# Will this change to a Trainium2 kernel pass its check?

The kernel runs 3 model parts in a row (ditxl, bertb, codegen350) on the 8 cores of one Trainium2 chip. It is written with Tile and Bass and kept as a source tree under src/, which a build step joins into one file. The check builds it, runs it in the instruction-level simulator with the race detector on, and compares the outputs with a reference. The source before the change passes.

## The change

~~~diff
--- a/src/codegen350/rot.py
+++ b/src/codegen350/rot.py
@@ -10,19 +10,19 @@
     t, s, dve = k.t, k.s, k.dve
     for out, value in (
         (t.c_rot4[:], 0.0), (t.c_row[:, 0, :], 1.0), (t.c_row[:, 1, :], 0.0), (t.c_one[:], 1.0), (t.c_hrow[:, 0, 0:64], 1.0), (t.c_hrow[:, 1, 64:128], 1.0),
-        (t.c_hrow[:, 0, 64:128], 0.0), (t.c_hrow[:, 1, 0:64], 0.0), (t.c_p[:], 0.0),
+        (t.c_hrow[:, 0, 64:128], 0.0), (t.c_hrow[:, 1, 0:64], 0.0),
     ):
         dve.memset(out, value).then_inc(s.cr_dve, 1)
 def rotation(k, bank):
     t, s, dve, pe = k.t, k.s, k.dve, k.pe
     dve.wait_ge(s.rows_c, 48)
-    dve.wait_ge(s.cr_dve, 11)
+    dve.wait_ge(s.cr_dve, 10)
     for h in range(2):
         for odd in range(2):
             at = slice(64 * h + odd, 64 * h + 32, 2)
             dve.tensor_copy(t.c_row[:, 0, at], t.c_cs[:, 0, :]).then_inc(s.cr_dve, 1)
             dve.tensor_scalar(t.c_row[:, 1, at], t.c_cs[:, 1, :], -1.0 if odd else 1.0, None, ALU.mult).then_inc(s.cr_dve, 1)
-    pe.wait_ge(s.cr_dve, 19)
+    pe.wait_ge(s.cr_dve, 18)
     ps = k.bank(bank)[:, 0:2]
     for i in range(2):
         last = pe.matmul(ps[:, i : i + 1], t.c_row[:, i, :], t.c_one[:], start=True, stop=True)
@@ -32,14 +32,15 @@
     dve.tensor_copy(t.c_csc[:], ps).then_inc(s.cr_dve, 1)
     dve.tensor_copy(t.c_swap[:, :, 0], pairs[:, :, 1]).then_inc(s.cr_dve, 1)
     dve.tensor_copy(t.c_swap[:, :, 1], pairs[:, :, 0]).then_inc(s.cr_dve, 1)
+    dve.wait_ge(s.cr_dve, 21)
+    dve.tensor_scalar(t.c_swap[:], t.c_swap[:], t.c_csc[:, 1:2], None, ALU.mult).then_inc(s.cr_dve, 1)
     dve.wait_ge(s.cr_dve, 22)
-    dve.tensor_scalar(t.c_swap[:], t.c_swap[:], t.c_csc[:, 1:2], None, ALU.mult).then_inc(s.cr_dve, 1)
-    dve.wait_ge(s.cr_dve, 23)
     swapped = t.c_swap[:].rearrange("p a two -> p (a two)")
     dve.scalar_tensor_tensor(t.c_rot[:], t.ident[:], t.c_csc[:, 0:1], swapped, ALU.mult, ALU.add).then_inc(s.cr_dve, 1)
-    dve.wait_ge(s.cr_dve, 24)
+    dve.wait_ge(s.cr_dve, 23)
     for i in range(4):
         h, r = i // 2, i % 2
         dve.tensor_copy(t.c_rot4[:, i, 64 * r : 64 * r + 64], t.c_rot[:, 64 * h : 64 * h + 64]).then_inc(s.cr_dve, 1)
-COLUMNS, ROT = 20, 28
+    dve.memset(t.c_p[:], 0.0).then_inc(s.cr_dve, 1)
+COLUMNS, ROT = 19, 28
 
--- a/src/ditxl/up.py
+++ b/src/ditxl/up.py
@@ -20,13 +20,14 @@
     t, s, act, n = k.t, k.s, k.act, c.CHUNKS[m]
     act.wait_ge(s.up_pe, 5 * u + m + 1)
     act.activation(t.d_hid[:n, m, :], k.bank(bank)[:n, :384], ACT.Gelu_apprx_tanh, bias=t.d_cols[:n, c.B_UP + m : c.B_UP + m + 1]).then_inc(s.up_act, 1)
-def late(k, m, bank):
+def late(k, m, bank, first=0, last_chunk=c.KC):
     t, s, pe, n = k.t, k.s, k.pe, c.CHUNKS[m]
     if m == 0:
         for p in range(c.PIECES):
             pe.wait_ge(getattr(s, f"x_h2_1{p}"), exchange.RECV)
         k.act.wait_ge(s.dn_pe, 9)
-    for j in range(c.KC):
+    for j in range(first, last_chunk):
         last = pe.matmul(k.bank(bank)[:n, :384], t.d_wup[:, j, 128 * m : 128 * m + n], t.d_h2a1[:, :, j, :], start=j == 0, stop=j == c.KC - 1)
-    last.then_inc(s.up_pe, 1)
+    if last_chunk == c.KC:
+        last.then_inc(s.up_pe, 1)
 
--- a/src/schedule.py
+++ b/src/schedule.py
@@ -60,20 +60,20 @@
     keys.turns(k, 0, (0, 4, 5))
     keys.turned(k, k.pe, 3)
     boproj.project(k)
-    up.late(k, 4, 2)
+    up.late(k, 4, 2, 0, 4)
     boproj.ln_start(k)
+    up.late(k, 4, 2, 4)
+    boproj.ln_end(k)
     k.pe.wait_ge(k.s.up_act, 8)
-    keys.turns(k, 3, (3,))
-    boproj.ln_end(k)
+    warm(k, 3, 3)
+    rot.ranks(k), rot.masks(k)
     k.act.preload_act_table(ACT.Gelu_apprx_tanh)
     up.gelu(k, 1, 3, 1), up.gelu(k, 1, 4, 2)
-    keys.turned(k, k.pe, 4)
     ff.up(k), ff.residual(k)
     k.act.preload_act_table_set("natural_log_exp_and_others")
-    keys.turns(k, 4, (6, 7))
+    keys.turns(k, 3, (6, 7))
     ff.down(k)
-    rot.ranks(k), rot.masks(k)
-    keys.turned(k, k.pe, 6)
+    keys.turned(k, k.pe, 5)
     ff.ln_start(k)
     down.down(k, 1, 0, 2)
     ff.ln_end(k)
@@ -84,13 +84,13 @@
     rot.rotation(k, 5)
     k.pe.wait_ge(k.s.bd_act, 5)
     k.pe.wait_ge(k.s.ro_act, 1)
-    keys.turns(k, 6, (6, 7, 0))
+    keys.turns(k, 5, (6, 7, 0))
     k.pe.wait_ge(k.s.ro_act, 2)
-    keys.turns(k, 9, (4,))
+    keys.turns(k, 8, (4,))
     k.pe.wait_ge(k.s.cr_dve, rot.COLUMNS)
-    keys.turns(k, 10, (5,))
-    keys.turned(k, k.pe, 9)
-    keys.turns(k, 11, (6,))
+    keys.turns(k, 9, (5,))
+    keys.turned(k, k.pe, 7)
+    keys.turns(k, 10, (6, 7))
     keys.turned(k, k.pe, 12)
     down.residual(k, 1)
 def codegen350(k):
--- a/src/stream_order.py
+++ b/src/stream_order.py
@@ -12,13 +12,13 @@
     g.rows(k)
     g.keys(k, 2)
     wait(s.x_mix0, RECV)
-    b.up(k, 0)
+    b.up(k, 0), b.up(k, 1)
     wait(s.at_pv, 2)
     wait(s.x_h2_02, RECV)
-    b.up(k, 1)
+    b.up(k, 2)
     wait(s.x_hand1, RECV)
     wait(s.op_pe, 10)
-    b.up(k, 2), b.up(k, 3), g.keys(k, 3), b.down(k, 0), g.keys(k, 0)
+    b.up(k, 3), g.keys(k, 3), b.down(k, 0), g.keys(k, 0)
     wait(s.x_bmix, RECV)
     b.down(k, 1), b.down(k, 2)
     wait(s.rd_pe, 3)
@@ -27,9 +27,8 @@
     g.qkv(k)
     wait(s.up_pe, 10)
     g.keys(k, 1)
-    wait(s.bu_pe, 3)
+    wait(s.x_hand_c, RECV)
     g.ff(k)
-    wait(s.x_hand_c, RECV)
     wait(s.bd_pe, 2)
     for i in range(4):
         g.values(k, i)
~~~

## Review

The change touches rot.py, up.py, schedule.py and stream_order.py. What does the current schedule.py order on each engine around the edited lines?

~~~text
$ cat -n src/schedule.py | sed -n '1,80p'
1	from concourse import mybir
2	from src.bertb import ff, qkv as bqkv
3	from src.bertb import heads as bheads
4	from src.bertb import oproj as boproj
5	from src.bertb import out as bout
6	from src.codegen350 import ff as cff
7	from src.codegen350 import keys, rot, scores
8	from src.codegen350 import qkv as cqkv
9	from src import stream_order as stream
10	from src.codegen350.load import COUNTS
11	from src.plan import FIRST, LOADED, SECOND, SUM
12	from src.common import exchange, setup
13	from src.common.warm import warm
14	from src.ditxl import columns, down, heads, ln1, load, mod, oproj, out, own, qkv, up
15	BF, ACT = mybir.dt.bfloat16, mybir.ActivationFunctionType
16	def first_vectors(k):
17	    mod.silu(k)
18	    load.short_rows(k)
19	    columns.first_biases(k, 6)
20	    mod.first(k, 7)
21	    load.late_rows(k)
22	def start(k):
23	    k.act.preload_act_table_set("exp_and_others")
24	    setup.constants(k)
25	    load.early(k)
26	    qkv.fixed(k)
27	    mod.cond(k, 7)
28	    k.act.preload_act_table_set("natural_log_exp_and_others")
29	    ln1.ln1(k, lambda: first_vectors(k), lambda: mod.first_total(k, 7))
30	    mod.apply_first(k)
31	def ditxl(k):
32	    heads.run(k)
33	    oproj.send_mix(k)
34	    mod.second_total(k, 4)
35	    own.own_rows(k, 4)
36	    bqkv.columns(k, 4)
37	    oproj.project(k, 0), oproj.ln2_start(k, 0), oproj.ln2_end(k, 0), oproj.send_h2(k, 0)
38	    oproj.project(k, 1)
39	    up.up(k, 0)
40	    oproj.ln2_start(k, 1)
41	    up.up(k, 1)
42	    oproj.ln2_end(k, 1), oproj.send_h2(k, 1)
43	    k.act.preload_act_table(ACT.Gelu_apprx_tanh)
44	    up.up(k, 2)
45	    bqkv.fixed(k)
46	    down.residual(k, 0)
47	    down.down(k, 0, 0, 6)
48	    down.down(k, 0, 6, 9)
49	    down.total(k, 0, 0), bqkv.hand_over(k, 0)
50	    down.total(k, 0, 1), bqkv.hand_over(k, 1)
51	    for m in range(3):
52	        up.late(k, m, m + 1), up.gelu(k, 1, m, m + 1)
53	    k.act.preload_act_table_set("natural_log_exp_and_others")
54	def bertb(k):
55	    bqkv.products(k), bqkv.empty(k)
56	    bheads.run(k, lambda: (down.total(k, 0, 2), boproj.residual(k)))
57	    boproj.send_mix(k, 8)
58	    up.late(k, 3, 1)
59	    k.pe.wait_ge(k.s.at_mix, 8)
60	    keys.turns(k, 0, (0, 4, 5))
61	    keys.turned(k, k.pe, 3)
62	    boproj.project(k)
63	    up.late(k, 4, 2)
64	    boproj.ln_start(k)
65	    k.pe.wait_ge(k.s.up_act, 8)
66	    keys.turns(k, 3, (3,))
67	    boproj.ln_end(k)
68	    k.act.preload_act_table(ACT.Gelu_apprx_tanh)
69	    up.gelu(k, 1, 3, 1), up.gelu(k, 1, 4, 2)
70	    keys.turned(k, k.pe, 4)
71	    ff.up(k), ff.residual(k)
72	    k.act.preload_act_table_set("natural_log_exp_and_others")
73	    keys.turns(k, 4, (6, 7))
74	    ff.down(k)
75	    rot.ranks(k), rot.masks(k)
76	    keys.turned(k, k.pe, 6)
77	    ff.ln_start(k)
78	    down.down(k, 1, 0, 2)
79	    ff.ln_end(k)
80	    cqkv.hand_over(k)
~~~

The edit to rot.py moves one memset and shifts the counts of cr_dve. Which increments and waits of cr_dve does rot.py hold before the change?

~~~text
$ cat -n src/codegen350/rot.py | sed -n '1,60p'
1	from src.common.kernel import ALU
2	from src.codegen350 import config as c
3	def ranks(k):
4	    t, s, dve = k.t, k.s, k.dve
5	    for arm in dve.switch_core_id(n=128):
6	        one = 1.0 if arm.logical % 8 == 0 else 0.0
7	        dve.memset(t.c_first[:], one).then_inc(s.cr_dve, 1)
8	        dve.memset(t.c_fr[:], one).then_inc(s.cr_dve, 1)
9	def masks(k):
10	    t, s, dve = k.t, k.s, k.dve
11	    for out, value in (
12	        (t.c_rot4[:], 0.0), (t.c_row[:, 0, :], 1.0), (t.c_row[:, 1, :], 0.0), (t.c_one[:], 1.0), (t.c_hrow[:, 0, 0:64], 1.0), (t.c_hrow[:, 1, 64:128], 1.0),
13	        (t.c_hrow[:, 0, 64:128], 0.0), (t.c_hrow[:, 1, 0:64], 0.0), (t.c_p[:], 0.0),
14	    ):
15	        dve.memset(out, value).then_inc(s.cr_dve, 1)
16	def rotation(k, bank):
17	    t, s, dve, pe = k.t, k.s, k.dve, k.pe
18	    dve.wait_ge(s.rows_c, 48)
19	    dve.wait_ge(s.cr_dve, 11)
20	    for h in range(2):
21	        for odd in range(2):
22	            at = slice(64 * h + odd, 64 * h + 32, 2)
23	            dve.tensor_copy(t.c_row[:, 0, at], t.c_cs[:, 0, :]).then_inc(s.cr_dve, 1)
24	            dve.tensor_scalar(t.c_row[:, 1, at], t.c_cs[:, 1, :], -1.0 if odd else 1.0, None, ALU.mult).then_inc(s.cr_dve, 1)
25	    pe.wait_ge(s.cr_dve, 19)
26	    ps = k.bank(bank)[:, 0:2]
27	    for i in range(2):
28	        last = pe.matmul(ps[:, i : i + 1], t.c_row[:, i, :], t.c_one[:], start=True, stop=True)
29	    last.then_inc(s.cr_pe, 1)
30	    pairs = t.ident[:].rearrange("p (a two) -> p a two", two=2)
31	    dve.wait_ge(s.cr_pe, 1)
32	    dve.tensor_copy(t.c_csc[:], ps).then_inc(s.cr_dve, 1)
33	    dve.tensor_copy(t.c_swap[:, :, 0], pairs[:, :, 1]).then_inc(s.cr_dve, 1)
34	    dve.tensor_copy(t.c_swap[:, :, 1], pairs[:, :, 0]).then_inc(s.cr_dve, 1)
35	    dve.wait_ge(s.cr_dve, 22)
36	    dve.tensor_scalar(t.c_swap[:], t.c_swap[:], t.c_csc[:, 1:2], None, ALU.mult).then_inc(s.cr_dve, 1)
37	    dve.wait_ge(s.cr_dve, 23)
38	    swapped = t.c_swap[:].rearrange("p a two -> p (a two)")
39	    dve.scalar_tensor_tensor(t.c_rot[:], t.ident[:], t.c_csc[:, 0:1], swapped, ALU.mult, ALU.add).then_inc(s.cr_dve, 1)
40	    dve.wait_ge(s.cr_dve, 24)
41	    for i in range(4):
42	        h, r = i // 2, i % 2
43	        dve.tensor_copy(t.c_rot4[:, i, 64 * r : 64 * r + 64], t.c_rot[:, 64 * h : 64 * h + 64]).then_inc(s.cr_dve, 1)
44	COLUMNS, ROT = 20, 28
~~~

Which files does src/ hold?

~~~text
$ wc -l src/*
    1 src/NAME
   12 src/bertb/config.py
   63 src/bertb/ff.py
   19 src/bertb/heads.py
   30 src/bertb/load.py
   44 src/bertb/oproj.py
   15 src/bertb/out.py
   34 src/bertb/plan.py
   70 src/bertb/qkv.py
  206 src/build.py
    8 src/codegen350/config.py
   60 src/codegen350/ff.py
   34 src/codegen350/keys.py
   25 src/codegen350/load.py
   38 src/codegen350/plan.py
   59 src/codegen350/qkv.py
   44 src/codegen350/rot.py
   84 src/codegen350/scores.py
   27 src/common/arena.py
  127 src/common/attn.py
   30 src/common/exchange.py
   18 src/common/kernel.py
   46 src/common/norm_t.py
   14 src/common/sems.py
   15 src/common/setup.py
   14 src/common/stream.py
    4 src/common/warm.py
   24 src/ditxl/columns.py
   14 src/ditxl/config.py
   54 src/ditxl/down.py
   31 src/ditxl/heads.py
   42 src/ditxl/ln1.py
   48 src/ditxl/load.py
   96 src/ditxl/mod.py
   60 src/ditxl/oproj.py
   17 src/ditxl/out.py
   16 src/ditxl/own.py
   53 src/ditxl/plan.py
   66 src/ditxl/qkv.py
   21 src/ditxl/stats.py
   31 src/ditxl/up.py
   27 src/main.py
   49 src/plan.py
  157 src/schedule.py
   37 src/stream_order.py
 1984 total
~~~

rot.py line 15 gives 8 masks after the change, with the two of ranks making the 10 of the new wait, and the final total stays 28. How do keys.turns and keys.turned count and choose banks, given that turn 3 moves from bank 3 to bank 6, after ff.up?

~~~text
$ cat -n src/codegen350/keys.py | sed -n '1,34p'
1	from src.common.kernel import BF
2	from src.common.stream import RING
3	from src.codegen350 import config as c
4	GROUPS = c.B // c.GROUP
5	def tile(k, b):
6	    t = k.t
7	    return (t.c_k0, t.c_k1, t.c_k2, t.c_k3)[b // c.PIECE], b % c.PIECE
8	def key_t(k, b):
9	    v, i = tile(k, b)
10	    return v[:, i, :]
11	ORDER = (6, 7, 8, 9, 10, 11, 0, 1, 2, 3, 4, 5)
12	def turn(k, r, bank):
13	    s, pe, engine = k.s, k.pe, (k.act, k.dve)[r % 2]
14	    first = c.GROUP * ORDER[r]
15	    v, i = tile(k, first)
16	    if i == 0:
17	        n = c.KEYS[first // c.PIECE]
18	        pe.wait_ge(k.ring[n % RING], 16 * (n // RING + 1))
19	    ps = k.bank(bank, dt=BF)
20	    for b in range(c.GROUP):
21	        last = pe.transpose(ps[:, 128 * b : 128 * b + 128], v[:, i + b, :], k.t.ident[:])
22	    last.then_inc(s.ck_pe, 1)
23	    engine.wait_ge(s.ck_pe, r + 1)
24	    out, src = v[:, i : i + c.GROUP, :], ps.rearrange("p (b n) -> p b n", n=128)
25	    if engine is k.act:
26	        engine.copy(out, src).then_inc(s.ck_act, 1)
27	    else:
28	        engine.tensor_copy(out, src).then_inc(s.ck_dve, 1)
29	def turns(k, first, banks):
30	    for i, bank in enumerate(banks):
31	        turn(k, first + i, bank)
32	def turned(k, engine, n):
33	    engine.wait_ge(k.s.ck_act, (n + 1) // 2)
34	    engine.wait_ge(k.s.ck_dve, n // 2)
~~~

turned(5) and turned(7) cover turns 3 to 6 on banks 6 and 7. The moved loads of b.up write bertb tiles. Where does the bertb plan place them?

~~~text
$ cat -n src/bertb/plan.py | sed -n '1,34p'
1	from concourse import mybir
2	from src.common.arena import run
3	from src.bertb.config import D, E, FF, HC, KC, L, NT, ROWS, T
4	BF, F32 = mybir.dt.bfloat16, mybir.dt.float32
5	def columns(at):
6	    return run(at, ("b_rows", [ROWS, 128], BF, "load", "qkv"), ("b_cols", [128, ROWS], F32, "qkv", "cout"), ("b_up", [HC, 128], BF, "load", "bup"))
7	UP, DN = [128, KC, 768], [128, 6, D]
8	def first(at):
9	    return run(
10	        at,
11	        ("b_wqkv", [128, 3, KC, 128], BF, "load", "bqkv"), ("b_wo", [128, KC, D], BF, "load", "boproj"), ("b_pT", [128, 2, NT, T], BF, "battn", "battn"),
12	        ("b_wup0", UP, BF, "load", "bup"), ("b_wup1", UP, BF, "load", "bup"),
13	    )
14	def ff(at):
15	    return run(at, ("b_wup2", UP, BF, "oproj", "bup"), ("b_wup3", UP, BF, "oproj", "bup"), ("b_wdn0", DN, BF, "oproj", "bdn"))
16	def over_round0(at):
17	    return run(at, ("b_wdn3", DN, BF, "bqkv", "bdn"))
18	def over_wo(at):
19	    return run(at, ("b_wdn1", DN, BF, "upc", "bdn"), ("b_wdn2", DN, BF, "upc", "bdn"), ("b_out", [L, D], BF, "bout", "bout"))
20	def over_up(at):
21	    return run(at, ("b_hid", [128, HC, L], BF, "bup", "bdn"), ("b_x1b", [128, KC, L], F32, "bup", "bdn"))
22	def acts(at):
23	    ch = [128, KC, L]
24	    return run(
25	        at,
26	        ("b_xa", [128, 8, KC, L], BF, "upc", "bqkv"),
27	        *((f"b_{n}{h}", [128, T], BF, "upc", "battn") for n in ("qT", "kT") for h in range(2)),
28	        ("b_vT", [128, T], BF, "bqkv", "bqkv"), ("b_vA", [128, NT, 2, E + 1], BF, "upc", "battn"),
29	        ("b_nmax", [128, 2 * NT], BF, "battn", "battn"), ("b_rec", [128, NT, 1], F32, "battn", "battn"),
30	        ("b_mix", [128, NT, 128], BF, "battn", "battn"), ("b_mr", [L, 8, 128], BF, "upc", "boproj"), ("b_mT", ch, BF, "boproj", "boproj"),
31	        ("b_xb", ch, F32, "bqkv", "boproj"), ("b_r", ch, F32, "boproj", "bdn"), ("b_rb", ch, BF, "boproj", "bdn"), ("b_c", ch, BF, "boproj", "bdn"),
32	        ("b_sq", ch, BF, "boproj", "bdn"), ("b_rstd", [128, L], F32, "boproj", "bdn"), ("b_t", ch, BF, "boproj", "bdn"),
33	        ("b_x1", ch, BF, "boproj", "bdn"), ("b_y", ch, BF, "bdn", "bout"),
34	    )
~~~

The bytes under the moved loads depend on the ditxl tiles too. Where does the ditxl plan place its tiles?

~~~text
$ cat -n src/ditxl/plan.py | sed -n '1,53p'
1	from concourse import mybir
2	from src.common.arena import run
3	from src.ditxl.config import D, E, KC, L, M1, M2, NT, ROWS, T
4	BF, F32 = mybir.dt.bfloat16, mybir.dt.float32
5	def columns(at):
6	    col = [128, KC]
7	    return run(
8	        at,
9	        ("d_rows", [ROWS, 128], BF, "load", "ln1"), ("d_cols", [128, ROWS], F32, "ln1", "cattn"), ("d_bm", [128, M2], F32, "ln1", "attn"),
10	        ("d_rows1", [M1, 128], BF, "load", "ln1"), ("d_b1", [128, M1], F32, "ln1", "ln1"), ("d_cond", [2, 128], BF, "load", "ln1"), ("d_cc", [128, 2], F32, "ln1", "ln1"),
11	        ("d_th", [128, 2], F32, "ln1", "ln1"), ("d_half", [128, 2], F32, "ln1", "ln1"), ("d_silu", [128, 2], BF, "ln1", "attn"),
12	        ("d_m1", [128, M1], F32, "ln1", "ln1"), ("d_m1r", [M1, 128], F32, "ln1", "ln1"),
13	        ("d_sh1", col, F32, "ln1", "qkv"), ("d_sc1", col, F32, "ln1", "qkv"),
14	        ("d_m2", [128, M2], F32, "qkv", "attn"), ("d_m2r", [M2, 128], F32, "qkv", "attn"),
15	        ("d_mod", [128, 4, KC], F32, "attn", "cattn"), ("d_mbo", col, F32, "attn", "oproj"), ("d_mbd", col, F32, "attn", "cattn"),
16	        ("d_st", [128, NT, 3, 6], F32, "ln1", "ln1"), ("d_mv", [128, NT, 2], F32, "ln1", "ln1"), ("d_rs", [128, NT], F32, "ln1", "ln1"),
17	        ("d_nmax", [128, 2 * NT], BF, "attn", "attn"), ("d_rec", [128, NT, 1], F32, "attn", "attn"),
18	    )
19	def early(at):
20	    x, at = run(at, ("d_x", [128, NT, D], BF, "load", "ln1"), ("d_xh", [128, 3, D], BF, "ln1", "ln1"))
21	    p, _ = run(x[0][3], ("d_pT", [128, 2, NT, T], BF, "attn", "attn"))
22	    qk, _ = run(x[0][3], ("d_qk", [128, NT, 288], BF, "qkv", "qkv"))
23	    xt, at = run(at, ("d_xT", [128, KC, T], BF, "ln1", "ln1"), ("d_wm1", [128, 128 * M1], BF, "load", "ln1"), ("d_wm1b", [16, 128 * M1], BF, "load", "ln1"))
24	    w, _ = run(xt[0][3], ("d_wm2", [128, 128 * M2], BF, "qkv", "attn"), ("d_wm2b", [16, 128 * M2], BF, "qkv", "attn"))
25	    rest, at = run(
26	        at,
27	        ("d_hT", [128, KC, T], BF, "ln1", "qkv"), ("d_wqkv", [128, 3, KC, 144], BF, "load", "qkv"),
28	        *((f"d_{n}T{h}", [128, T], BF, "load", "attn") for n in "qk" for h in range(2)), ("d_vA", [128, NT, 2, E + 1], BF, "load", "attn"),
29	    )
30	    return x + p + qk + xt + w + rest, at
31	def middle(at):
32	    return run(at, ("d_wo", [128, KC, D], BF, "load", "oproj"), ("d_wup", [128, KC, 576], BF, "load", "boproj"), ("d_wdn", [128, 5, D], BF, "load", "cqkv"))
33	def rows(at):
34	    ch, f = [128, 2, KC, L], "oproj"
35	    first, mid = run(
36	        at,
37	        ("d_mix", [128, NT, 144], BF, "attn", "attn"), ("d_mr", [L, 2, 8, 144], BF, "load", f), ("d_xo", [2 * L, D], BF, "load", f),
38	        ("d_xb", ch, F32, "attn", f), ("d_mT", ch, BF, f, f), ("d_rb", ch, BF, f, f), ("d_c", ch, BF, f, f),
39	        ("d_sq", ch, BF, f, f), ("d_rstd", [128, 2, L], F32, f, f), ("d_t", ch, BF, f, f),
40	    )
41	    blocks, _ = run(mid, ("d_m1a", [M1, 8, 128], F32, "load", "ln1"), ("d_m2a", [M2, 8, 128], F32, "load", "attn"))
42	    last, end = run(
43	        mid,
44	        ("d_h2", ch, BF, f, "upn"), ("d_out", [L, 2, D], BF, "upn", "cattn"), ("d_r", ch, F32, f, "cattn"), ("d_y", ch, BF, "dnc", "cattn"),
45	    )
46	    return first + blocks + last, end
47	def ff(at):
48	    every = [128, 8, KC, L]
49	    return run(
50	        at,
51	        ("d_h2a0", every, BF, "oproj", "upn"), ("d_pr0", every, BF, "oproj", "upn"), ("d_h2a1", every, BF, "oproj", "boproj"),
52	        ("d_hid", [128, 5, 384], BF, "upc", "cqkv"), ("d_part", every, BF, "dnc", "cattn"), ("d_pr1", every, BF, "oproj", "cattn"),
53	    )
~~~

Three plans exist by name in src/. How does src/plan.py combine them and what shares bytes?

~~~text
$ cat -n src/plan.py | sed -n '1,49p'
1	from concourse import mybir
2	from src.common.arena import BASE, END, run
3	from src.bertb import plan as b
4	from src.codegen350 import plan as c
5	from src.ditxl import plan as d
6	BF, F32 = mybir.dt.bfloat16, mybir.dt.float32
7	f, z = "load", "cout"
8	CONST, at = run(
9	    0,
10	    ("ident", [128, 128], BF, f, z), ("ones", [128, 128], BF, f, z), ("ident_f", [128, 128], F32, f, z), ("eps6", [128, 1], F32, f, z), ("eps5", [128, 1], F32, f, z),
11	)
12	D_COLS, at = d.columns(at)
13	B_COLS, at = b.columns(at)
14	C_CONSTS, EARLY_AT = c.consts(at)
15	EARLY, MIDDLE_AT = d.early(EARLY_AT)
16	D_FF, b_ff_at = d.ff(EARLY_AT)
17	B_FF, k0_at = b.ff(b_ff_at)
18	K0, k0_end = c.key(k0_at, 0, "oproj")
19	B_ROUND0, round0_end = b.over_round0(EARLY_AT)
20	C_RECEIVED, received_end = c.received(round0_end)
21	C_WO, _ = c.wo(EARLY_AT)
22	C_WEIGHTS, weights_end = c.weights(b_ff_at)
23	MIDDLE, ROWS_AT = d.middle(MIDDLE_AT)
24	ff_at = MIDDLE_AT + 20736
25	B_OVER_WO, over_wo_end = b.over_wo(MIDDLE_AT)
26	V012, _ = c.values(MIDDLE_AT, 0, 1, 2)
27	V3, _ = c.values(b_ff_at + 18432, 3)
28	C_VALUES = C_RECEIVED + V012 + V3 + C_WO
29	B_OVER_UP, k1_at = b.over_up(ff_at)
30	K1, k1_end = c.key(k1_at, 1, "bup")
31	ROWS, FIRST_AT = d.rows(ROWS_AT)
32	B_ACTS, acts_end = b.acts(ROWS_AT)
33	B_FIRST, k2_at = b.first(FIRST_AT)
34	C_WQKV, _ = c.wqkv(FIRST_AT)
35	C_ACTS, c_acts_end = c.acts(FIRST_AT + 13824)
36	K2, k3_at = c.key(k2_at, 2, "load")
37	K3, end = c.key(k3_at, 3, "load")
38	PLAN = CONST + D_COLS + B_COLS + C_CONSTS + EARLY + D_FF + B_FF + C_VALUES + C_WEIGHTS + MIDDLE + B_ROUND0 + B_OVER_WO + B_OVER_UP
39	PLAN += C_WQKV + ROWS + B_ACTS + B_FIRST + C_ACTS + K0 + K1 + K2 + K3
40	FREE = END - BASE - end
41	assert received_end <= EARLY_AT + 2 * 6912 and k0_end <= MIDDLE_AT and weights_end <= k0_at and over_wo_end <= ff_at and k1_end <= ff_at + 10368
42	assert c_acts_end <= k2_at and acts_end <= FIRST_AT, (c_acts_end - k2_at, acts_end - FIRST_AT)
43	assert FREE >= 0, FREE
44	LOADED = {"late_v": {"c_v0", "c_v1", "c_v2", "c_v3", "c_wo"}}
45	LATE = LOADED["late_v"]
46	NEW = {"c_nmax", "c_mrow", "c_ps", "c_dd", "c_u", "c_mix", "c_part", "b_out"}
47	SUM = {"c_part", "c_pr", "c_blk", "c_y", "ident"}
48	FIRST = {n for n, *_ in PLAN} - LATE - NEW - SUM | {"ident"}
49	SECOND = NEW | LATE | {"c_sb", "c_nm", "c_p", "c_xm", "c_z", "c_v", "c_hid", "c_wdn", "c_hrow", "c_fr", "c_bdn", "ones", "ident", "b_y"}
~~~

The turns and masks move around ff.up and ff.down. Which banks, tiles and waits do they use, and what do they read from the up weights?

~~~text
$ cat -n src/bertb/ff.py | sed -n '1,63p'
1	from src.common.kernel import ACT, ALU
2	from src.common.norm_t import Norm, affine, center, copies, mean_pe, scaled, variance
3	from src.common.stream import RING
4	from src.bertb import config as c
5	UP, DOWN, STATS = (3, 0, 1), (4, 5), (6, 7)
6	PER = c.HC // 3
7	def up(k):
8	    t, s, pe, act = k.t, k.s, k.pe, k.act
9	    pe.wait_ge(s.rows_u, 16)
10	    at = lambda q, i: k.bank(UP[q])[:, c.L * i : c.L * i + c.L]
11	    for q in range(3):
12	        if q == 2:
13	            pe.wait_ge(s.up_act, 9)
14	        for i in range(PER):
15	            m = PER * q + i
16	            pe.matmul(at(q, i), t.b_up[:], t.ident[: c.HC, m : m + 1].to_broadcast([c.HC, c.L]), start=i == 0, stop=False, skip_group_check=True)
17	    for q in range(3):
18	        for i in range(PER):
19	            m = PER * q + i
20	            if m % 6 == 0:
21	                n = c.WUP[m // 6]
22	                w = (t.b_wup0, t.b_wup1, t.b_wup2, t.b_wup3)[m // 6]
23	                pe.wait_ge(k.ring[n % RING], 16 * (n // RING + 1))
24	            for j in range(c.KC):
25	                if m == 0:
26	                    pe.wait_ge(s.bo_dve, 7 + j)
27	                last = pe.matmul(at(q, i), w[:, j, 128 * (m % 6) : 128 * (m % 6) + 128], t.b_x1[:, j, :], start=False, stop=j == c.KC - 1, skip_group_check=True)
28	        last.then_inc(s.bu_pe, 1)
29	        act.wait_ge(s.bu_pe, q + 1)
30	        act.activation(t.b_hid[:, PER * q : PER * q + PER, :], k.bank(UP[q])[:, : PER * c.L].rearrange("p (m l) -> p m l", l=c.L), ACT.Gelu_apprx_tanh).then_inc(s.bu_act, 1)
31	def residual(k):
32	    t, s, dve = k.t, k.s, k.dve
33	    dve.wait_ge(s.bo_dve, 12)
34	    dve.tensor_tensor(t.b_x1b[:], t.b_x1[:], t.b_cols[:, c.B_DOWN : c.B_DOWN + 6].unsqueeze(2).to_broadcast([128, c.KC, c.L]), ALU.add).then_inc(s.bd_dve, 1)
35	def down(k):
36	    t, s, pe, dve = k.t, k.s, k.pe, k.dve
37	    for q in range(3):
38	        pe.wait_ge(s.bu_act, q + 1)
39	        for n in ((0, 1), (2,), (3,))[q]:
40	            n = c.WDN[n]
41	            pe.wait_ge(k.ring[n % RING], 16 * (n // RING + 1))
42	        for f in range(c.KC):
43	            out = k.bank(DOWN[f // 3])[:, c.L * (f % 3) : c.L * (f % 3) + c.L]
44	            for j in range(PER * q, PER * q + PER):
45	                w = (t.b_wdn0, t.b_wdn1, t.b_wdn2, t.b_wdn3)[j // 6]
46	                last = pe.matmul(out, w[:, j % 6, 128 * f : 128 * f + 128], t.b_hid[:, j, :], start=j == 0 and f % 3 == 0, stop=j == c.HC - 1, skip_group_check=True)
47	            if q == 2 and f % 3 == 2:
48	                last.then_inc(s.bd_pe, 1)
49	    dve.wait_ge(s.bd_dve, 1)
50	    for g in range(2):
51	        dve.wait_ge(s.bd_pe, g + 1)
52	        f = slice(3 * g, 3 * g + 3)
53	        out = k.bank(DOWN[g])[:, : 3 * c.L].rearrange("p (f l) -> p f l", l=c.L)
54	        dve.tensor_tensor(t.b_r[:, f, :], out, t.b_x1b[:, f, :], ALU.add).then_inc(s.bd_dve, 1)
55	def ln(k):
56	    t, s = k.t, k.s
57	    return Norm(t.b_r[:], t.b_rb[:], t.b_c[:], t.b_sq[:], t.b_rstd[:], t.b_t[:], t.eps5[:], c.D, STATS, (s.bd_pe, s.bd_dve, s.bd_act), {"pe": 2, "dve": 1, "act": 0})
58	def ln_start(k):
59	    m = ln(k)
60	    copies(k, m, 2), mean_pe(k, m, 2), center(k, m, 2)
61	def ln_end(k):
62	    m, t = ln(k), k.t
63	    variance(k, m, 2), scaled(k, m, 2), affine(k, m, 2, t.b_y[:], t.b_cols[:, c.G_M : c.G_M + 6], t.b_cols[:, c.B_M : c.B_M + 6])
~~~

The ff lines close bank 3 (up_act 8 stands before warm) and banks 6 and 7 (bo_dve waits in ff.up, turned(5) before ff.ln). Still open: g.ff without bu_pe 3 and b.up(2) earlier. The last wait before g.ff is now x_hand_c instead of bu_pe 3. What does cqkv.hand_over wait for, and what does it send?

~~~text
$ cat -n src/codegen350/qkv.py | sed -n '1,59p'
1	from src.common import exchange
2	from src.common.kernel import ALU
3	from src.common.norm_t import Norm, affine, center, mean_pe, scaled, variance
4	from src.codegen350 import config as c
5	BANKS = {"q": 0, "k": 4, "v": 5, "qr": 1, "kr": 2}
6	STATS = (6, 7)
7	def hand_over(k):
8	    k.pool.wait_ge(k.s.bd_dve, 11)
9	    exchange.gather(k, k.t.c_ya[:], k.t.b_y[:], k.s.x_hand_c, "R p k l -> S p R k l")
10	def ln(k):
11	    t, s = k.t, k.s
12	    base = {"pe": 0, "dve": 1, "act": -1}
13	    return Norm(t.c_x[:], t.c_x[:], t.c_c[:], t.c_sq[:], t.c_rstd[:], t.c_t[:], t.eps5[:], c.D, STATS, (s.cl_pe, s.cl_dve, s.cl_act), base, c.SUMS)
14	def ln_start(k):
15	    t, s, m = k.t, k.s, ln(k)
16	    k.dve.wait_ge(s.x_hand_c, exchange.RECV)
17	    for i in range(2):
18	        k.dve.tensor_copy(t.c_x[:, :, 48 * i : 48 * i + 48], t.c_ya[:, 6 + i, :, :]).then_inc(s.cl_dve, 1)
19	    k.pe.wait_ge(s.cl_dve, 2)
20	    mean_pe(k, m, 1), center(k, m, 1)
21	def ln_end(k):
22	    t, s, m = k.t, k.s, ln(k)
23	    variance(k, m, 1), scaled(k, m, 1)
24	    affine(k, m, 1, t.c_hT[:], t.b_cols[:, 46:54], t.b_cols[:, 54:62], [j % c.XC for j in range(c.KC)])
25	    k.dve.tensor_scalar(t.c_xm[:], t.c_x[:], t.c_first[:], None, ALU.mult).then_inc(s.cl_dve, 1)
26	def products(k):
27	    t, s, pe, dve, act = k.t, k.s, k.pe, k.dve, k.act
28	    for i, n in enumerate("qkv"):
29	        ps = k.bank(BANKS[n])[:, : c.B]
30	        if i == 0:
31	            pe.wait_ge(s.late_q, 48)
32	        for j in range(c.KC):
33	            if i == 0:
34	                pe.wait_ge(s.cl_dve, 5 + j)
35	            last = pe.matmul(ps, t.c_wqkv[:, i, j, :], t.c_hT[:, j, :], start=j == 0, stop=j == c.KC - 1)
36	        last.then_inc(s.cq_pe, 1)
37	    act.wait_ge(s.cq_pe, 3)
38	    for h in range(2):
39	        act.copy(t.c_v[:, h, :], k.bank(BANKS["v"])[64 * h : 64 * h + 64, : c.B]).then_inc(s.cq_act, 1)
40	    qr = k.bank(BANKS["qr"])[:, : 4 * c.B].rearrange("p (i b) -> p i b", i=4)
41	    kr = k.bank(BANKS["kr"])[:, : 2 * c.B].rearrange("p (h b) -> p h b", h=2)
42	    dve.wait_ge(s.cq_pe, 1)
43	    dve.tensor_copy(t.c_q[:], k.bank(BANKS["q"])[:, : c.B]).then_inc(s.cq_dve, 1)
44	    pe.wait_ge(s.cq_dve, 1)
45	    for i in range(4):
46	        last = pe.matmul(qr[:, i, :], t.c_rot4[:, i, :], t.c_q[:], start=True, stop=True)
47	    last.then_inc(s.cq_pe, 1)
48	    dve.wait_ge(s.cq_pe, 2)
49	    dve.tensor_copy(t.c_k[:], k.bank(BANKS["k"])[:, : c.B]).then_inc(s.cq_dve, 1)
50	    dve.wait_ge(s.cq_pe, 4)
51	    dve.tensor_copy(t.c_qbd[:], qr).then_inc(s.cq_dve, 1)
52	    pe.wait_ge(s.cq_dve, 2)
53	    for h in range(2):
54	        last = pe.matmul(kr[:, h, :], t.c_rot4[:, 2 * h, :], t.c_k[:], start=True, stop=True)
55	    last.then_inc(s.cq_pe, 1)
56	    dve.wait_ge(s.cq_pe, 5)
57	    dve.wait_ge(s.cq_dve, 3)
58	    own = t.c_qbd[:64].rearrange("p (h r) b -> p h r b", h=2)[:, :, 0, :]
59	    dve.tensor_mul(t.c_z[:], own, kr[:64]).then_inc(s.cq_dve, 1)
~~~

cqkv.hand_over waits bd_dve 11 and gathers from the senders into c_ya. b_wup2 lies at b_ff_at in the early region, where the plan places d_wm1, d_wm1b, d_wm2b and d_hT. Which waits stand before and after the matmuls that read the modulation weights?

~~~text
$ cat -n src/ditxl/mod.py | sed -n '1,80p'
1	from src.common import exchange
2	from src.common.kernel import ACT, ALU, BF
3	from src.common.setup import IDENT
4	from src.common.stream import RING
5	from src.ditxl import config as c
6	def cond(k, bank):
7	    t, s = k.t, k.s
8	    k.pe.wait_ge(s.su_pool, IDENT)
9	    k.pe.wait_ge(s.rows_m, 32)
10	    ps = k.bank(bank, dt=BF)[:, :2]
11	    k.pe.transpose(ps, t.d_cond[:], t.ident[:2, :2]).then_inc(s.md_pe, 1)
12	    k.dve.wait_ge(s.md_pe, 1)
13	    k.dve.tensor_copy(t.d_cc[:], ps).then_inc(s.md_dve, 1)
14	    k.act.wait_ge(s.md_dve, 1)
15	    k.act.activation(t.d_th[:], t.d_cc[:], ACT.Tanh, scale=0.5).then_inc(s.md_act, 1)
16	    k.dve.wait_ge(s.md_dve, 1)
17	    k.dve.tensor_scalar(t.d_half[:], t.d_cc[:], 0.5, None, ALU.mult).then_inc(s.md_dve, 1)
18	def silu(k):
19	    t, s = k.t, k.s
20	    k.dve.wait_ge(s.md_dve, 2)
21	    k.dve.wait_ge(s.md_act, 1)
22	    k.dve.scalar_tensor_tensor(t.d_silu[:], t.d_th[:], 1.0, t.d_half[:], ALU.add, ALU.mult).then_inc(s.md_dve, 1)
23	def sums(k, ps, w, blocks, load):
24	    t, s, pe = k.t, k.s, k.pe
25	    pe.wait_ge(k.ring[load % RING], 16 * (load // RING + 1))
26	    pe.wait_ge(s.md_dve, 3)
27	    for b in blocks:
28	        pe.matmul(ps[:, b : b + 1], w[:, 128 * b : 128 * b + 128], t.d_silu[:, 0:1], start=b == 0, stop=False, skip_group_check=True)
29	def rest(k, ps, w, n, load, mine, pe_at):
30	    t, s, pe, dve = k.t, k.s, k.pe, k.dve
31	    pe.wait_ge(k.ring[load % RING], 16 * (load // RING + 1))
32	    for b in range(n):
33	        last = pe.matmul(ps[:, b : b + 1], w[:, 128 * b : 128 * b + 128], t.d_silu[:16, 1:2], start=False, stop=True, skip_group_check=True)
34	    last.then_inc(s.md_pe, 1)
35	    dve.wait_ge(s.md_pe, pe_at + 1)
36	    dve.tensor_copy(mine[:], ps[:, :n]).then_inc(s.md_dve, 1)
37	def rows(k, ps, n, mine, out, pe_at, dve_at):
38	    t, s, pe, dve = k.t, k.s, k.pe, k.dve
39	    pe.wait_ge(s.md_dve, dve_at + 1)
40	    pe.wait_ge(s.su_pool, IDENT + 1)
41	    pe.matmul(ps[:n, :128], mine[:], t.ident_f[:], start=True, stop=True).then_inc(s.md_pe, 1)
42	    dve.wait_ge(s.md_pe, pe_at + 2)
43	    dve.tensor_copy(out[:], ps[:n, :128]).then_inc(s.md_dve, 1)
44	    k.pool.wait_ge(s.md_dve, dve_at + 2)
45	def total(k, bank, n, every, sem, dve_at):
46	    t, s, pe = k.t, k.s, k.pe
47	    pe.wait_ge(sem, exchange.RECV)
48	    pe.wait_ge(s.md_dve, dve_at + 2)
49	    for r in range(8):
50	        last = pe.matmul(k.bank(bank)[:, :n], every[:, r, :], t.ident_f[:n, :n], start=r == 0, stop=r == 7)
51	    last.then_inc(s.md_pe, 1)
52	def first(k, bank):
53	    t, ps = k.t, k.bank(bank)
54	    sums(k, ps, t.d_wm1, range(c.M1), c.WM1)
55	    rest(k, ps, t.d_wm1b, c.M1, c.WM1 + 1, t.d_m1, 1)
56	    rows(k, ps, c.M1, t.d_m1, t.d_m1r, 1, 3)
57	    exchange.gather(k, t.d_m1a[:], t.d_m1r[:], k.s.x_m1, "R b f -> S b R f")
58	def first_total(k, bank):
59	    t, s, dve = k.t, k.s, k.dve
60	    total(k, bank, c.M1, t.d_m1a, s.x_m1, 3)
61	    ps = k.bank(bank)
62	    dve.wait_ge(s.md_pe, 4)
63	    dve.wait_ge(s.b1_dve, 1)
64	    dve.tensor_add(t.d_sh1[:], ps[:, 0:9], t.d_b1[:, 0:9]).then_inc(s.md_dve, 1)
65	    dve.tensor_add(t.d_sc1[:], ps[:, 9:18], t.d_b1[:, 9:18]).then_inc(s.md_dve, 1)
66	def apply_first(k):
67	    t, s, dve, act = k.t, k.s, k.dve, k.act
68	    dve.wait_ge(s.md_dve, 7)
69	    dve.wait_ge(s.ln_ev, c.NT)
70	    act.wait_ge(s.md_dve, 7)
71	    act.wait_ge(s.ln_ev, c.NT)
72	    for j in range(c.KC):
73	        sc, sh = t.d_sc1[:, j : j + 1], t.d_sh1[:, j : j + 1]
74	        if j % 3 == 2:
75	            act.activation(t.d_hT[:, j, :], t.d_xT[:, j, :], ACT.Identity, bias=sh, scale=sc).then_inc(s.md_ha, 1)
76	        else:
77	            dve.tensor_scalar(t.d_hT[:, j, :], t.d_xT[:, j, :], sc, sh, ALU.mult, ALU.add).then_inc(s.md_h, 1)
78	def second_sums(k, bank):
79	    sums(k, k.bank(bank), k.t.d_wm2, range(c.M2), c.WM2)
80	def second_rest(k, bank):
~~~

mod.py line 47 treats RECV as all eight blocks. x_h2_02 now releases b.up(2) without op_pe 10. What do project, ln2 and send_h2 wait for, and which tiles do they read?

~~~text
$ cat -n src/ditxl/oproj.py | sed -n '1,60p'
1	from src.common import exchange
2	from src.common.kernel import ALU, BF
3	from src.common.norm_t import Norm, affine, center, copies, mean_pe, scaled, variance
4	from src.common.stream import RING
5	from src.ditxl import config as c
6	PE, DVE, ACT = 6, 15, 6
7	TURN = (0, 4)
8	GROUP = ((1, 2, 3), (5, 0, 4))
9	STATS = ((6, 7), (5, 0))
10	def send_mix(k):
11	    t, s = k.t, k.s
12	    k.pool.wait_ge(s.at_mix, 4)
13	    for u, h in enumerate(c.HALVES):
14	        exchange.scatter(k, t.d_mr[:, u], t.d_mix[64 * h : 64 * h + 64], (s.x_mix0, s.x_mix1)[u], "R (S a) j f -> S (a j) R f")
15	def project(k, u):
16	    t, s, pe, dve = k.t, k.s, k.pe, k.dve
17	    mr = t.d_mr[:, u].rearrange("p r f -> p (r f)")
18	    ps = k.bank(TURN[u], dt=BF)[:, : c.KC * c.L].rearrange("p (f l) -> p f l", l=c.L)
19	    pe.wait_ge((s.x_mix0, s.x_mix1)[u], exchange.RECV)
20	    if u == 0:
21	        pe.wait_ge(s.bc_dve, 1)
22	    for f in range(c.KC):
23	        last = pe.transpose(ps[:, f, :], mr[:, 128 * f : 128 * f + 128], t.ident[: c.L, : c.L])
24	    last.then_inc(s.op_pe, 1)
25	    dve.wait_ge(s.op_pe, PE * u + 1)
26	    dve.tensor_tensor(t.d_mT[:, u], ps, t.d_cols[:, c.B_V : c.B_V + 9].unsqueeze(2).to_broadcast([128, c.KC, c.L]), ALU.add).then_inc(s.op_dve, 1)
27	    pe.wait_ge(s.op_dve, DVE * u + 1)
28	    if u == 0:
29	        for i in (c.WO, c.WO + 1):
30	            pe.wait_ge(k.ring[i % RING], 16 * (i // RING + 1))
31	    for g in range(3):
32	        out = k.bank(GROUP[u][g])
33	        for m in range(3):
34	            f = 3 * g + m
35	            for j in range(c.KC):
36	                last = pe.matmul(out[:, c.L * m : c.L * m + c.L], t.d_wo[:, j, 128 * f : 128 * f + 128], t.d_mT[:, u, j, :], start=j == 0, stop=j == c.KC - 1)
37	        last.then_inc(s.op_pe, 1)
38	        dve.wait_ge(s.op_pe, PE * u + 2 + g)
39	        for m in range(3):
40	            f = 3 * g + m
41	            last = dve.scalar_tensor_tensor(t.d_r[:, u, f, :], out[:, c.L * m : c.L * m + c.L], t.d_mod[:, 0, f : f + 1], t.d_xb[:, u, f, :], ALU.mult, ALU.add)
42	        last.then_inc(s.op_dve, 1)
43	def ln2(k, u):
44	    t, s = k.t, k.s
45	    base = {"pe": PE * u + 4, "dve": DVE * u + 1, "act": ACT * u}
46	    return Norm(t.d_r[:, u], t.d_rb[:, u], t.d_c[:, u], t.d_sq[:, u], t.d_rstd[:, u], t.d_t[:, u], t.eps6[:], c.D, STATS[u], (s.op_pe, s.op_dve, s.op_act), base)
47	def ln2_start(k, u):
48	    m = ln2(k, u)
49	    copies(k, m, 3), mean_pe(k, m, 3), center(k, m, 3)
50	def ln2_end(k, u):
51	    m, t = ln2(k, u), k.t
52	    variance(k, m, 3), scaled(k, m, 3), affine(k, m, 3, t.d_h2[:, u], t.d_mod[:, 2, :], t.d_mod[:, 1, :])
53	def send_h2(k, u):
54	    t, s = k.t, k.s
55	    for p in range(c.PIECES):
56	        k.pool.wait_ge(s.op_dve, DVE * u + 6 + 3 * p + 3)
57	        if p and u == 0:
58	            k.pool.wait_ge(s.sent_h2, exchange.SENT * p)
59	        f = slice(3 * p, 3 * p + 3)
60	        exchange.gather(k, (t.d_h2a0, t.d_h2a1)[u][:, :, f, :], t.d_h2[:, u, f, :], getattr(s, f"x_h2_{u}{p}"), "R p k l -> S p R k l", sent=s.sent_h2)
~~~

The sizes in the ditxl plan depend on constants not yet printed. What are the constants of the config files?

~~~text
$ grep -rnE '^[A-Z_0-9, ()]+ = (\(|\[|[0-9D]|range|\{)' src
src/main.py:6:ALL = ("core_a", "core_b", "hbm")
src/ditxl/down.py:5:BANKS = ((0, 4, 5), (1, 2, 3))
src/ditxl/down.py:6:SUM_BANKS = ((6, 7, 6), (1, 2, 1))
src/ditxl/config.py:1:D, T, E, FF = 1152, 768, 72, 4608
src/ditxl/config.py:2:KC = 9
src/ditxl/config.py:3:NT = 6
src/ditxl/config.py:4:SCALE = 0.11785113
src/ditxl/config.py:5:EPS = 1e-6
src/ditxl/config.py:6:HID = 576
src/ditxl/config.py:7:CHUNKS = [128, 128, 128, 128, 64]
src/ditxl/config.py:8:L = 48
src/ditxl/config.py:9:HALVES = (1, 0)
src/ditxl/config.py:10:PIECES = 3
src/ditxl/config.py:11:AUG = 96
src/ditxl/config.py:12:M1, M2 = 18, 36
src/ditxl/config.py:13:B_MOD, B_O, B_DOWN, B_V, B_UP, B_Q, B_K, ROWS = 0, 36, 45, 54, 63, 68, 70, 72
src/ditxl/config.py:14:X, WM1, WK, WO, WM2, XO, WUP, WDN = (0, 1, 4, 5, 6, 7), 2, 8, 9, 11, 13, 15, 16
src/ditxl/up.py:5:BANKS = (1, 2, 3, 6, 7)
src/ditxl/load.py:30:ROW_DMAS = 8
src/ditxl/qkv.py:4:TILE_BANK = (6, 7, 0, 1, 2, 3)
src/ditxl/qkv.py:5:V_BANK = (4, 5)
src/ditxl/qkv.py:6:TURN_BANK = ((6, 0), (2, 6))
src/ditxl/qkv.py:15:FIXED = 7
src/ditxl/out.py:4:BANKS = ((0, 4), (1, 2))
src/ditxl/oproj.py:6:PE, DVE, ACT = 6, 15, 6
src/ditxl/oproj.py:7:TURN = (0, 4)
src/ditxl/oproj.py:8:GROUP = ((1, 2, 3), (5, 0, 4))
src/ditxl/oproj.py:9:STATS = ((6, 7), (5, 0))
src/common/arena.py:3:BASE, END = 16512, 229344
src/common/arena.py:4:BANK = 512
src/common/arena.py:5:BANKS = 8
src/common/arena.py:6:PHASES = ["load", "ln1", "qkv", "attn", "oproj", "upc", "dnc", "upn", "bqkv", "battn", "dnn", "nout", "boproj", "bup", "bdn", "bout", "cqkv", "cattn", "cout"]
src/common/arena.py:7:SIZE = {mybir.dt.bfloat16: 2, mybir.dt.float32: 4}
src/common/stream.py:1:RING = 8
src/common/stream.py:2:NAMES = [f"stream{i}" for i in range(RING)]
src/common/setup.py:15:IDENT = 4
src/common/exchange.py:2:RECV = 16
src/common/exchange.py:3:SENT = 16
src/common/exchange.py:4:TO0 = 4
src/common/sems.py:2:DITXL = (
(84 lines in all)
~~~

The issue order of the stream is unchanged. op_pe also serves as the PE semaphore of the norm. The library side of RECV and the interleaved PSUM groups were not read.

## Verdict

1. Early b.up(2): b_wup2 starts at b_ff_at = EARLY_AT + 38400 (3*6912 + 3840 + 2*6912) and lies over the end of d_wm1, d_wm1b, the end of d_wm2b, and d_hT. PE reads those before oproj.project, whose result feeds x_h2_02, still awaited. Ring order is unchanged.
2. g.ff lost bu_pe 3. The core's send on x_hand_c follows its wait on bd_dve 11, and b_y needs bd_pe and all of bu_act (ff.py 38 to 54). RECV likely includes the own core, since mod.total reads all eight blocks after it.
3. cr_dve: 2 + 8 = 10, +8 = 18, +3 = 21, 22, 23, +4 +1 = 28. COLUMNS 19 is the copy that frees bank 5. c_p's memset is inside ROT 28 and follows ff.ln_end on DVE.
4. Turns: banks 6, 7 for turns 3, 4; turned(5) precedes ff.ln_start and turn 5 in bank 6. turned(7) covers turns 5 and 6 before banks 6 and 7 return. Banks 0, 4, 5 keep ro_act 1, 2 and COLUMNS. No cycle was found.
5. Split up.late(4): one up_pe increment, before ln_end, so b_x1b (bo_dve 12) still follows the d_wup reads.
6. warm in bank 3 follows up_act 8 and precedes ff.up on PE.
7. Step 2 weighs most and likely holds.

Forecast: passes.

## The check

~~~text
tile_stack_ditxl_bertb_codegen350.py: 43 modules, 1823 lines
Relative error of output 0 in the simulator: 2.491e-03
Relative error of output 1 in the simulator: 5.698e-03
Relative error of output 2 in the simulator: 7.306e-03
1 passed
~~~

## What the pass rests on

The check passed, as the verdict said. The plan puts c_wup and c_wdn at b_ff_at, the bytes of b_wup2 and b_wup3, and the change replaced bu_pe 3 by x_hand_c before g.ff. Does the kernel fail if g.ff is issued ahead of that wait?

In src/stream_order.py the wait on x_hand_c now stands before g.ff, which writes c_wup and c_wdn at b_ff_at, over b_wup2 and b_wup3. It implies that the own core has finished ff.up, through bd_dve 11 and the broadcast of b_y. With g.ff ahead of it, up_pe 10 and the earlier waits remain, and these come before ff.up on PE. The weight DMAs can then write while PE still reads b_wup2 or b_wup3 in ff.up, with nothing ordering the two.

~~~diff
--- a/src/stream_order.py
+++ b/src/stream_order.py
@@ -27,8 +27,8 @@
     g.qkv(k)
     wait(s.up_pe, 10)
     g.keys(k, 1)
+    g.ff(k)
     wait(s.x_hand_c, RECV)
-    g.ff(k)
     wait(s.bd_pe, 2)
     for i in range(4):
         g.values(k, i)
~~~

The race detector likely reports a RaceCondition between the DMA that writes c_wup or c_wdn and the PE matmuls of ff.up that read b_wup2 or b_wup3.

~~~text
tile_stack_ditxl_bertb_codegen350.py: 43 modules, 1823 lines
E   concourse.bass_interp.WorkerRaceCondition: Worker process crashed during simulation: 1 (exit code 1), 2 (exit code 1), 3 (exit code 1), 4 (exit code 1), 5 (exit code 1), 6 (exit code 1), 7 (exit code 1), 8 (exit code 1)
E   Worker 1 raised bass_rust.RaceCondition: Single-core race (core 0)
E   WRITE(timed_kernel/c_wup_168) without proper synchronization with prior op READ(timed_kernel/b_wup2_159) which is PE instruction #1079, but this WRITE is only synchronized with PE instructions through #973. The current op is SDMA packets on HWDGE queue of SP (qSPDynamicHW) engines 0,1,2,3,4,5,6,7,8,9,10,11,12,13,14,15 (#62 on engine 0).
E   Prior Instruction I-3717 :  PE Matmult wait:S[stream3]>=64 out=[dt.float32@banks_set+192:[[4096, 128], [1, 48]]] in=[dt.bfloat16@timed_kernel/b_x1_215_set:[[288, 128], [1, 48]], dt.bfloat16@timed_kernel/b_wup2_159_set:[[4608, 128], [1, 128]]] start_tensor_calc=False stop_tensor_calc=False tile_size=(128, 128) tile_position=(0, 0)  layer=timed_kernel
E   Current Instruction I-1507 :  SP DMACopy out=[dt.bfloat16@timed_kernel/c_wup_168_set:[[4096, 128], [512, 8], [1, 512]]] in=[dt.bfloat16@codegen350_w_up_set:[[512, 128], [65536, 8], [1, 512]]] queue=qSPDynamicHW mode=Copy oob_is_err=True cce_op=AluOpType.bypass single_packet=False ant_dge_precooked=True  update:S[late_f]+=16 layer=timed_kernel
E   Prior READ AP: PhysicalAccessPattern(ap=[[4608, 128], [1, 128]], offset=0, dtype=dt.bfloat16, dynamic_ap_info=None, memref='timed_kernel/b_wup2_159', memsetref='timed_kernel/b_wup2_159_set', shape_register=None, bass_ap=None)
E   Current WRITE AP: PhysicalAccessPattern(ap=[[4096, 128], [512, 8], [1, 512]], offset=0, dtype=dt.bfloat16, dynamic_ap_info=None, memref='timed_kernel/c_wup_168', memsetref='timed_kernel/c_wup_168_set', shape_register=None, bass_ap=None)
E   Shadow view of prior READ:89
E   Shadow view of current WRITE:2020
E   Prior Instruction Traceback:
E     File "test_sim_stack_ditxl_bertb_codegen350.py", line 1161, in test_tile_stack_ditxl_bertb_codegen350
E       _rtest()
E     File "test_sim_stack_ditxl_bertb_codegen350.py", line 867, in test_tile_stack_ditxl_bertb_codegen350
E       _ret = tile_stack_ditxl_bertb_codegen350_kernel(tc, ins, outs)
E     File "src/main.py:27, in tile_stack_ditxl_bertb_codegen350_kernel
E       schedule__program(k)
E     File "src/schedule.py:137, in schedule__program
E       schedule__bertb(k)
E     File "src/schedule.py:72, in schedule__bertb
E       bertb_ff__up(k), bertb_ff__residual(k)
E     File "src/bertb/ff.py:27, in bertb_ff__up
E       last = pe.matmul(at(q, i), w[:, j, 128 * (m % 6) : 128 * (m % 6) + 128], t.b_x1[:, j, :], start=False, stop=j == bertb_config__KC - 1, skip_group_check=True)
E   Current Instruction Traceback:
E     File "test_sim_stack_ditxl_bertb_codegen350.py", line 1161, in test_tile_stack_ditxl_bertb_codegen350
E       _rtest()
E     File "test_sim_stack_ditxl_bertb_codegen350.py", line 867, in test_tile_stack_ditxl_bertb_codegen350
E       _ret = tile_stack_ditxl_bertb_codegen350_kernel(tc, ins, outs)
E     File "src/main.py:27, in tile_stack_ditxl_bertb_codegen350_kernel
E       schedule__program(k)
E     File "src/schedule.py:134, in schedule__program
E       stream_order__stream(k)
E     File "src/stream_order.py:30, in stream_order__stream
E       codegen350_load__ff(k)
E     File "src/codegen350/load.py:19, in codegen350_load__ff
E       k.sp.dma_start(dst[:], k.ins["codegen350_w_" + n].rearrange("(k p) n -> p k n", p=128)).then_inc(k.s.late_f, 16)
E   caused by RuntimeError: in instruction I-1507: OpDebugInfo(OpDebugInfoData { op_name: None, tensorizer_id: None, filename: Some("tile_stack_ditxl_bertb_codegen350.py"), lineno: Some(314), bass_funcname: Some("codegen350_load__ff"), kernel_name: Some("test_tile_stack_ditxl_bertb_codegen350:timed_kernel"), 
E   (The other workers' errors are in this exception's `raised`, and on stderr.)
1 failed
~~~

## Why

In src/stream_order.py the change drops the wait on bu_pe 3, and g.ff, which writes c_wup over bytes of b_wup2, now follows the wait on x_hand_c. In src/codegen350/qkv.py a core sends its own b_y on x_hand_c after bd_dve 11, so after ff.up. The changed kernel passed; with g.ff ahead of x_hand_c, the check raised RaceCondition: the c_wup write was ordered with PE only through #973, while #1079 read b_wup2. That the 16 of RECV include the core's own share is an inference. The runs do not isolate the early b.up(2), the cr_dve counts, the moved turns or the split up.late.

The load of c_wup held behind bu_pe 3 or x_hand_c, and failed when up_pe 10 was the last PE count awaited ahead of it.

Read before the verdict: src/schedule.py:1-80, src/codegen350/rot.py:1-60, src/codegen350/keys.py:1-34, src/bertb/plan.py:1-34, src/ditxl/plan.py:1-53, src/plan.py:1-49, src/bertb/ff.py:1-63, src/codegen350/qkv.py:1-59, src/ditxl/mod.py:1-80, src/ditxl/oproj.py:1-60.
